# Will this change to a Trainium2 kernel pass its check?

The kernel runs 3 model parts in a row (sana, mpt1b, qwenmoe) on the 8 cores of one Trainium2 chip. It is written with Tile and Bass and kept as a source tree under src/, which a build step joins into one file. The check builds it, runs it in the instruction-level simulator with the race detector on, and compares the outputs with a reference. The source before the change passes.

## The change

~~~diff
--- a/src/common/consts.py
+++ b/src/common/consts.py
@@ -34,7 +34,7 @@
         pairs.append((rows[at + full:at + full + 1, 0:rest], vec[full * P:][None, :]))
         spots.append((name, at, full + 1))
         at += full + 1
-    kit.stream.load(rows, [], pairs)
+    kit.stream.load(rows, pairs, queue=kit.nc.scalar)
     cols = kit.mem.place("block_cols", [P, at], F32)
     for name, first, n in spots:
         kit.live[name] = cols[:, first:first + n]
--- a/src/mpt1b/loads.py
+++ b/src/mpt1b/loads.py
@@ -10,15 +10,15 @@
     live, ins = kit.live, kit.ins
     live["wqkv_m"] = w = kit.mem.place("wqkv_m", [P, 3, cfg.STEPS, cfg.OWN], BF16)
     kit.stream.load(w, [(w[:, j].rearrange("p (c j) n -> p c (j n)", j=2), pairs_of(ins[f"mpt1b_w_{x}"])) for j, x in enumerate("qkv")])
-def projection(kit):
+def projection(kit, after):
     kit.live["wo_m"] = wo = kit.mem.place("wo_m", [P, cfg.STEPS, cfg.OWN], BF16)
-    kit.stream.load(wo, [(wo[:], steps_of(kit.ins["mpt1b_w_o"]))])
-def mlp_up(kit, after):
+    kit.stream.load(wo, [(wo[:], steps_of(kit.ins["mpt1b_w_o"]))], after=after)
+def mlp_up(kit):
     kit.live["wup_m"] = {}
     src = pairs_of(kit.ins["mpt1b_w_up"])
     for c in range(0, 8, 2):
         up = kit.mem.place("wup_m", [P, 4, cfg.HIDDEN], BF16)
-        kit.stream.load(up, [(up[:].rearrange("p (c j) n -> p c (j n)", j=2), src[:, c:c + 2, :])], after=after, short=True)
+        kit.stream.load(up, [(up[:].rearrange("p (c j) n -> p c (j n)", j=2), src[:, c:c + 2, :])], short=True)
         kit.live["wup_m"] |= {2 * c + s: up[:, s, :] for s in range(4)}
 def mlp_down(kit):
     kit.live["wdn_m"] = {}
--- a/src/mpt1b/order.py
+++ b/src/mpt1b/order.py
@@ -35,18 +35,20 @@
         mlp.normalize(kit, 1)
         mlp.statistics(kit, 2)
         mlp.normalize(kit, 2)
-def products(kit, shared, load, send, later):
+def products(kit, shared, send, later, fill):
     live, mem = kit.live, kit.mem
     live |= {"hid_m": {}, "hidT_m": {}}
     live["recv_m"] = {i: mem.place("recv_m", [P, 8, cfg.OWN], BF16) for i in range(cfg.TILES)}
     live["y1"] = kit.nc.dram_tensor("y1_all", [cfg.TILES * P, cfg.WIDTH], BF16)
     with kit.exchange.block("out", [*(x[:] for x in live["recv_m"].values()), live["y1"][:, :], *shared], 11):
-        load(kit, mlp.up(kit, 0, 0))
+        mlp.up(kit, 0, 0)
         mlp.up(kit, 0, 1)
         mlp.turn(kit, 0, 0)
         mlp.up(kit, 1, 0)
         mlp.turn(kit, 0, 1)
+        fill(kit, range(0, 4))
         mlp.down(kit, 0)
+        fill(kit, range(4, 8))
         mlp.up(kit, 1, 1)
         mlp.turn(kit, 1, 0)
         send(kit, 0)
--- a/src/qwenmoe/loads.py
+++ b/src/qwenmoe/loads.py
@@ -3,13 +3,13 @@
 from src.qwenmoe import config as cfg
 def columns(ins):
     return [("g_a_q", ins["qwenmoe_g_a"], cfg.STEPS)]
-def projections(kit, after):
+def projections(kit):
     live, mem, ins = kit.live, kit.mem, kit.ins
     live["wqkv_q"] = w = mem.place("wqkv_q", [P, 3, cfg.STEPS, cfg.OWN], BF16)
     live["brow_q"] = b = mem.place("brow_q", [1, 3 * cfg.OWN], BF16)
     live["turn_q"] = t = mem.place("turn_q", [cfg.SEQS, 2, 64], BF16)
     n = cfg.OWN
-    kit.stream.load(w, [(w[:, j], ins[f"qwenmoe_w_{x}"].rearrange("(p t) n -> p t n", p=P)) for j, x in enumerate("qkv")], after=after)
+    kit.stream.load(w, [(w[:, j], ins[f"qwenmoe_w_{x}"].rearrange("(p t) n -> p t n", p=P)) for j, x in enumerate("qkv")])
     kit.stream.load(b, [], [(b[:, j * n:(j + 1) * n], ins[f"qwenmoe_b_{x}"][None, :]) for j, x in enumerate("qkv")])
     kit.stream.load(t, [], [(t[:, j, :], ins[f"qwenmoe_{x}"][:, :].to_broadcast([cfg.SEQS, 64])) for j, x in enumerate(("cos", "sin"))])
     live["diag_q"] = d = mem.place("diag_q", [P, cfg.PAIRS, cfg.PAIRS], BF16)
--- a/src/qwenmoe/plan.py
+++ b/src/qwenmoe/plan.py
@@ -1,6 +1,6 @@
 SPANS = {
     "wqkv_q": ("outer", 0, 24576, 1), "diag_q": ("outer", 24576, 2048, 1), "brow_q": ("outer", 26624, 1536, 1), "turn_q": ("outer", 28160, 256, 1),
-    "v_q": ("proj", 0, 8192, 2), "kT_q": ("acts", 36864, 16448, 1), "k_q": ("early", 0, 8192, 2), "wo_q": ("up", 0, 8192, 1),
+    "v_q": ("proj", 0, 8192, 2), "kT_q": ("acts", 36864, 16448, 1), "k_q": ("proj", 0, 8192, 2), "wo_q": ("up", 0, 8192, 1),
     "parts_q": ("proj", 28672, 4096, 1), "x_q": ("acts", 8192, 4096, 1), "pick": ("const", 1504, 32, 1),
     "h_q": ("turn", 0, 4096, 1), "y2_q": ("turn", 4096, 4096, 1), "hT_q": ("turn", 8192, 512, 1), "vrow_q": ("turn", 8704, 512, 1),
     "turned_q": ("turn", 9216, 1024, 1), "turn_a": ("turn", 10240, 1024, 1), "turn_b": ("turn", 11264, 1024, 1),
--- a/src/sana/loads.py
+++ b/src/sana/loads.py
@@ -20,6 +20,8 @@
         kit.live[name] = cols[:, k, :]
     kit.stream.load(raw, [], pairs)
     return lambda: kit.nc.vector.tensor_copy(out=cols[:], in_=raw[:])
+def begin(kit):
+    kit.live |= {"x": {}, "wkv": {}, "wq": {}}
 def row_load(kit, i, queue=None):
     kit.live["x"][i] = x = kit.mem.place("x_s", [P, cfg.WIDTH], BF16)
     kit.stream.load(x, [(x[:], kit.ins["sana_x"][i * P:(i + 1) * P, :])], queue=queue)
@@ -33,10 +35,6 @@
     if last:
         out += [(dst[0:64, b - a, :], w[b * P:cfg.WIDTH, cols]), (dst[64:65, b - a, :], bias[None, cols])]
     return out
-def first_rows(kit):
-    kit.live |= {"x": {}, "wkv": {}, "wq": {}}
-    row_load(kit, 0, kit.nc.scalar)
-    row_load(kit, 1, kit.nc.scalar)
 def keys_values(kit):
     live, mem = kit.live, kit.mem
     for c, chunk in enumerate(CHUNKS):
--- a/src/sana/order.py
+++ b/src/sana/order.py
@@ -2,9 +2,11 @@
 from src.common.kit import ACT, BF16, F32, P
 from src.sana import config as cfg, heads, ln_in, loads, mlp
 def first_half(kit, next_load):
-    loads.first_rows(kit)
+    loads.begin(kit)
+    loads.row_load(kit, 0, kit.nc.scalar)
     consts.identity(kit)
     turn_columns = consts.block_columns(kit, loads.first_columns(kit.ins))
+    loads.row_load(kit, 1, kit.nc.scalar)
     loads.keys_values(kit)
     consts.build(kit)
     evac.load_table(kit, ACT.Gelu_apprx_tanh)
@@ -12,21 +14,22 @@
     heads.begin(kit)
     ln_in.stats(kit, 0, range(5))
     ln_in.finish(kit, 0)
-    turn_columns()
     for i in range(cfg.TILES):
         more = i + 1 < cfg.TILES
         if more:
             ln_in.stats(kit, i + 1, range(0, 2))
         ln_in.apply(kit, i)
+        if i == 0:
+            turn_columns()
         ln_in.turn(kit, i)
         if more:
             ln_in.stats(kit, i + 1, range(2, 5))
             ln_in.finish(kit, i + 1)
-        if i == 0:
+        if i == 1:
             loads.queries(kit)
+        if i == 2:
             loads.residuals(kit)
             loads.mix_share(kit)
-        if i == 1:
             own_columns = loads.own_columns(kit, ("g_m", "b_m"))
             loads.row_share(kit, "wup", "sana_w_mup", "sana_b_mup")
             loads.row_share(kit, "wdn", "sana_w_mdown", "sana_b_mdown")
@@ -43,7 +46,7 @@
     live["stat"] = {i: mem.place("stat_all", [P, 8, 6], F32) for i in cfg.ORDER}
     mlp.add_ones(kit, live["h2_all"])
     return [live["mix_all"][:], live["h2_all"][:], *(x[:] for x in live["stat"].values())]
-def mixes(kit, fill):
+def mixes(kit):
     a, b, c, d = cfg.ORDER
     heads.keys_values_out(kit, cfg.TILES - 1)
     with kit.exchange.block("mix", buffers(kit), 12):
@@ -57,12 +60,11 @@
             (heads.mix, b), (heads.turn_queries, c), (heads.queries, d), (heads.send_mix, b),
             (heads.mix, c), (heads.turn_queries, d), (heads.send_mix, c), (heads.mix, d), (heads.send_mix, d),
             (mlp.project, a), (mlp.project, b), (mlp.statistics, a), (mlp.project, c), (mlp.normalize, a), (mlp.statistics, b),
-            (fill[0], range(0, 2)),
-            (mlp.project, d), (mlp.normalize, b), (mlp.up, a), (mlp.statistics, c), (mlp.normalize, c), (fill[0], range(2, 4)),
+            (mlp.project, d), (mlp.normalize, b), (mlp.up, a), (mlp.statistics, c), (mlp.normalize, c),
             (mlp.up, b), (mlp.statistics, d), (mlp.normalize, d),
         ):
             stage(kit, i)
-def products(kit, next_shared, next_rows, fill):
+def products(kit, next_shared, next_rows):
     live, mem = kit.live, kit.mem
     live["hid_all"] = hid = mem.place("hidall_s", [P, cfg.TILES, cfg.STEPS, P], BF16)
     a, b, c, d = cfg.ORDER
@@ -73,7 +75,7 @@
             (mlp.down_start, a), (mlp.up_out, d), (mlp.down, a),
             (mlp.down_start, b), (mlp.down, b), (next_rows[0], a),
             (mlp.down_start, c), (mlp.down, c), (next_rows[1], a), (next_rows[0], b),
-            (mlp.down_start, d), (mlp.down, d), (next_rows[1], b), (next_rows[0], c), (fill[0], range(4, 8)), (next_rows[1], c),
+            (mlp.down_start, d), (mlp.down, d), (next_rows[1], b), (next_rows[0], c), (next_rows[1], c),
         ):
             stage(kit, i)
 
--- a/src/schedule.py
+++ b/src/schedule.py
@@ -9,29 +9,25 @@
     with kit.tc.manual_schedule(engines=ENGINES):
         stages(kit)
 def stages(kit):
-    sana.first_half(kit, early_weights)
+    sana.first_half(kit, mpt_loads.attention)
     columns = consts.columns(kit, mpt_loads.columns(kit.ins) + qwen_loads.columns(kit.ins)), mpt_loads.slopes(kit)
+    sana.mixes(kit)
+    sana.products(kit, mpt_attention.begin(kit), (mpt_attention.statistics, mpt_attention.normalize))
     for finish in columns:
         finish()
-    keys = (qwen_loads.turn_keys,)
-    qwen_loads.cached(kit, "k")
-    sana.mixes(kit, keys)
-    sana.products(kit, mpt_attention.begin(kit), (mpt_attention.statistics, mpt_attention.normalize), keys)
-    mpt_loads.mlp_up(kit, kit.live["turned"])
+    mpt_loads.projection(kit, kit.live["turned"])
+    mpt_loads.mlp_up(kit)
     mpt_loads.mlp_down(kit)
     mpt.attention(kit)
     shared = qwen.begin(kit)
     kit.live["y0"] = y0 = kit.nc.dram_tensor("y0_all", [sana_config.ROWS, sana_config.WIDTH], BF16)
-    mpt.products(kit, [*shared, y0[:, :]], qwen_weights, send_y0, [qwen.ln_in, qwen.qkv, first_output, qwen.attend, qwen.project])
-def early_weights(kit):
-    mpt_loads.attention(kit)
-    mpt_loads.projection(kit)
-def qwen_weights(kit, after):
-    qwen_loads.projections(kit, after)
-    qwen_loads.cached(kit, "v")
+    qwen_loads.cached(kit, "k")
+    qwen_loads.projections(kit)
+    mpt.products(kit, [*shared, y0[:, :]], send_y0, [qwen.ln_in, qwen.qkv, first_output, qwen.attend, qwen.project], qwen_loads.turn_keys)
 def send_y0(kit, i):
     sana_mlp.send_y0(kit, i)
 def first_output(kit):
+    qwen_loads.cached(kit, "v")
     qwen_loads.output(kit)
     for i in range(sana_config.TILES):
         sana_mlp.store(kit, i)
~~~

## Review

The diff alters one load in src/common/consts.py: the rows staged by block_columns move to the scalar queue, and pairs shift into another argument position. It also moves turn_columns and the finish calls later. Which tiles does this file place, and what do columns and block_columns return for the later calls?

~~~text
$ cat -n src/common/consts.py | sed -n '1,75p'
1	from concourse.masks import make_identity
2	from src.common import transpose
3	from src.common.kit import ALU, BF16, F32, P
4	def identity(kit):
5	    kit.live["ident"] = ident = kit.mem.place("ident", [P, P], BF16)
6	    make_identity(kit.nc, ident[:])
7	    kit.live["power"] = power = kit.mem.place("power", [P, 1], F32)
8	    kit.nc.gpsimd.memset(power[:], -0.5)
9	def build(kit):
10	    nc, live = kit.nc, kit.live
11	    live["ones"] = ones = kit.mem.place("ones", [P, P], BF16)
12	    nc.gpsimd.memset(ones[:], 1.0)
13	    live["mask"] = mask = kit.mem.place("mask", [P, P], BF16)
14	    nc.gpsimd.memset(mask[:], 0.0)
15	    for b in range(4):
16	        nc.gpsimd.memset(mask[32 * b:32 * b + 32, 32 * b:32 * b + 32], 1.0)
17	def columns(kit, vectors):
18	    width = sum(n for _, _, n in vectors)
19	    raw, cols = kit.mem.place("cols_raw", [P, width], BF16), kit.mem.place("cols", [P, width], F32)
20	    pairs, at = [], 0
21	    for name, vec, n in vectors:
22	        pairs.append((raw[:, at:at + n], vec.rearrange("(p n) -> p n", n=n)))
23	        kit.live[name] = cols[:, at:at + n]
24	        at += n
25	    kit.stream.load(raw, [], pairs)
26	    return lambda: kit.nc.vector.tensor_copy(out=cols[:], in_=raw[:])
27	def block_columns(kit, vectors):
28	    rows = kit.mem.place("rows", [P, P], BF16)
29	    kit.nc.gpsimd.memset(rows[:], 0.0)
30	    pairs, spots, at = [], [], 0
31	    for name, vec in vectors:
32	        full, rest = vec.shape[0] // P, vec.shape[0] % P
33	        pairs.append((rows[at:at + full, :], vec[0:full * P].rearrange("(r c) -> r c", c=P)))
34	        pairs.append((rows[at + full:at + full + 1, 0:rest], vec[full * P:][None, :]))
35	        spots.append((name, at, full + 1))
36	        at += full + 1
37	    kit.stream.load(rows, [], pairs)
38	    cols = kit.mem.place("block_cols", [P, at], F32)
39	    for name, first, n in spots:
40	        kit.live[name] = cols[:, first:first + n]
41	    def turn():
42	        bank = transpose.blocks(kit, [rows[:]])
43	        kit.nc.vector.tensor_copy(out=cols[:], in_=bank[:, 0, 0:at])
44	    return turn
~~~

columns publishes slices of cols under live names at once (line 23), but only the returned function at line 26 fills cols. The diff now calls finish after sana.products, which runs mpt_attention.normalize through next_rows. Which vectors do the columns lists name, and which lines read those names, such as g_a_m or slopes?

~~~text
$ grep -rnE 'g_a_|b_a_|slope|cols_raw|block_cols|"cols"|"rows"|def columns|own_columns' src
src/mpt1b/plan.py:3:    "slope": ("const", 1440, 8, 1), "slope_raw": ("const", 1472, 4, 1),
src/mpt1b/attention.py:12:        nc.vector.tensor_scalar(alibi[:, h, :], gap[:], live["slope"][:, h:h + 1], None, op0=ALU.mult)
src/mpt1b/attention.py:28:    rows.turn_and_send(kit, h[:], live["hT_m"][:, row_tile - cfg.FIRST], "tr2", live["g_a_m"], pairs=True)
src/mpt1b/loads.py:3:def columns(ins):
src/mpt1b/loads.py:4:    return [("g_a_m", ins["mpt1b_g_a"], 2), ("g_m_m", ins["mpt1b_g_m"], 2)]
src/mpt1b/loads.py:30:def slopes(kit):
src/mpt1b/loads.py:31:    raw = kit.mem.place("slope_raw", [P, cfg.HEADS], BF16)
src/mpt1b/loads.py:32:    kit.stream.load(raw, [], [(raw[:], kit.ins["mpt1b_slope"][None, :].to_broadcast([P, cfg.HEADS]))])
src/mpt1b/loads.py:33:    kit.live["slope"] = slope = kit.mem.place("slope", [P, cfg.HEADS], F32)
src/mpt1b/loads.py:34:    return lambda: kit.nc.vector.tensor_scalar(slope[:], raw[:], -1.0, None, op0=kit.alu.mult)
src/main.py:12:        "mpt1b_g_a": vec, "mpt1b_g_m": vec, "mpt1b_slope": vec,
src/qwenmoe/attention.py:14:        gain = live["g_a_q"][:, first:first + 8].unsqueeze(2).to_broadcast([P, 8, cfg.SEQS])
src/qwenmoe/loads.py:4:def columns(ins):
src/qwenmoe/loads.py:5:    return [("g_a_q", ins["qwenmoe_g_a"], cfg.STEPS)]
src/sana/order.py:30:            own_columns = loads.own_columns(kit, ("g_m", "b_m"))
src/sana/order.py:37:    own_columns()
src/sana/loads.py:13:def own_columns(kit, names):
src/schedule.py:13:    columns = consts.columns(kit, mpt_loads.columns(kit.ins) + qwen_loads.columns(kit.ins)), mpt_loads.slopes(kit)
src/common/arena.py:12:    ("rows", 8128),
src/common/arena.py:16:    "ident": ("const", 0, 256, 1), "mask": ("const", 256, 256, 1), "ones": ("const", 512, 256, 1), "rows": ("const", 768, 256, 1),
src/common/arena.py:17:    "block_cols": ("const", 1024, 160, 1), "cols": ("const", 1184, 160, 1), "cols_raw": ("small", 1600, 96, 1), "spare": ("const", 1408, 4, 1), "power": ("const", 1376, 4, 1),
src/common/arena.py:19:    "stat_own": ("small", 640, 32, 4), "stat_all": ("rows", 6784, 192, 7),
src/common/arena.py:21:    "x1": ("rows", 0, 1120, 4), "y0": ("rows", 4480, 576, 4),
src/common/consts.py:17:def columns(kit, vectors):
src/common/consts.py:19:    raw, cols = kit.mem.place("cols_raw", [P, width], BF16), kit.mem.place("cols", [P, width], F32)
src/common/consts.py:28:    rows = kit.mem.place("rows", [P, P], BF16)
src/common/consts.py:38:    cols = kit.mem.place("block_cols", [P, at], F32)
~~~

The columns lists name g_a_m, g_m_m and g_a_q; src/mpt1b/attention.py line 28 passes g_a_m to rows.turn_and_send, and line 12 multiplies by slope. The open hazard is a read of cols or slope before the moved finish. Which functions hold lines 12 and 28, and are they the begin, statistics and normalize that the diff runs inside sana.products?

~~~text
$ cat -n src/mpt1b/attention.py | sed -n '1,60p'
1	from src.common import evac, matmul, norm, rows, softmax, transpose
2	from src.common.kit import ALU, BF16, F32, P
3	from src.mpt1b import config as cfg
4	N = cfg.OWN
5	def biases(kit):
6	    nc, mem, live = kit.nc, kit.mem, kit.live
7	    n = cfg.TILES * P
8	    gap = mem.place("gap", [P, n], F32)
9	    nc.gpsimd.iota(gap[:], pattern=[[-1, n]], base=n - P, channel_multiplier=1, allow_small_or_imprecise_dtypes=True)
10	    live["alibi"] = alibi = mem.place("alibi", [P, cfg.HEADS, n], F32)
11	    for h in range(cfg.HEADS):
12	        nc.vector.tensor_scalar(alibi[:, h, :], gap[:], live["slope"][:, h:h + 1], None, op0=ALU.mult)
13	        nc.gpsimd.affine_select(out=alibi[:, h, :], in_=alibi[:, h, :], pattern=[[-1, n]], compare_op=ALU.is_ge,
14	                                fill=cfg.MASKED, base=n - P, channel_multiplier=1)
15	def begin(kit):
16	    live, mem = kit.live, kit.mem
17	    live["hT_m"] = hT = mem.place("hT_m", [P, cfg.TILES, cfg.STEPS, P], BF16)
18	    live["stat_y0"] = {i + cfg.FIRST: mem.place("stat_all", [P, 8, 6], F32) for i in range(cfg.TILES)}
19	    live["kT_m"] = mem.place("kT_m", [P, cfg.HEADS, cfg.TILES * P], BF16)
20	    live["v_m"] = mem.place("v_m", [P, cfg.TILES, N], BF16)
21	    live |= {"qk_m": {}, "qT_m": {}, "p_m": {}, "ab_m": {}, "ln1_m": {}}
22	    return [hT[:], *(x[:] for x in live["stat_y0"].values())]
23	def statistics(kit, row_tile):
24	    kit.live["ln1_m"][row_tile] = norm.finish(kit, kit.live["stat_y0"][row_tile][:], cfg.EPS)
25	def normalize(kit, row_tile):
26	    live = kit.live
27	    h = rows.normalized(kit, live["y0_own"][row_tile][:, 0:N], live["ln1_m"][row_tile])
28	    rows.turn_and_send(kit, h[:], live["hT_m"][:, row_tile - cfg.FIRST], "tr2", live["g_a_m"], pairs=True)
29	def qkv(kit, i, part=range(cfg.STEPS)):
30	    live, mem, nc = kit.live, kit.mem, kit.nc
31	    hT, w = live["hT_m"], live["wqkv_m"]
32	    if part[0] == 0:
33	        live["ab_m"][i] = mem.bank("ab", [P, 2 * N]), mem.bank("c", [P, N])
34	    ab, c = live["ab_m"][i]
35	    for s in part:
36	        edge = dict(start=s == 0, stop=s == cfg.STEPS - 1)
37	        nc.tensor.matmul(ab[:], lhsT=hT[:, i, s, :], rhs=w[:, 0:2, s, :], **edge)
38	        nc.tensor.matmul(c[:], lhsT=hT[:, i, s, :], rhs=w[:, 2, s, :], **edge)
39	    if part[-1] == cfg.STEPS - 1:
40	        live["qk_m"][i] = qk = mem.place("qk_m", [P, 2 * N], BF16)
41	        evac.copy(kit, qk[:], ab[:], "dve")
42	        evac.copy(kit, live["v_m"][:, i, :], c[:], "act")
43	def turn_qk(kit, i):
44	    live = kit.live
45	    bank = transpose.blocks(kit, [live["qk_m"][i][:, b * P:(b + 1) * P] for b in range(4)], "tr2")
46	    live["qT_m"][i] = qT = kit.mem.place("qT_m", [P, cfg.HEADS, P], BF16)
47	    evac.copy(kit, qT[:], bank[:, 0:2, :], "act")
48	    evac.copy(kit, live["kT_m"][:, :, i * P:(i + 1) * P], bank[:, 2:4, :], "dve")
49	def scores(kit, i):
50	    live, mem, nc = kit.live, kit.mem, kit.nc
51	    n, full = (i + 1) * P, cfg.TILES * P
52	    for h in range(cfg.HEADS):
53	        bank = mem.bank("s", [P, n])
54	        nc.tensor.matmul(bank[:], lhsT=live["qT_m"][i][:, h, :], rhs=live["kT_m"][:, h, 0:n], start=True, stop=True)
55	        s = mem.place("s_m", [P, full], F32)
56	        nc.vector.scalar_tensor_tensor(s[:, :n], bank[:], cfg.SCALE, live["alibi"][:, h, full - n:], op0=ALU.mult, op1=ALU.add)
57	        live["p_m"][i, h] = softmax.rows(kit, s[:, :n], P)
58	def values(kit, i):
59	    live, mem = kit.live, kit.mem
60	    mixed = mem.place("mixed_m", [P, cfg.HEADS, P], BF16)
~~~

The same grep gave plan.py and arena.py as the places of the tiles, and line 28 of src/mpt1b/attention.py hands g_a_m to rows.turn_and_send. Does that helper in src/common/rows.py really read its gain argument on an engine, and which engine is it?

~~~text
$ cat -n src/common/rows.py | sed -n '1,40p'
1	from src.common import evac, norm, transpose
2	from src.common.kit import BF16, F32, P
3	def send_stats(kit, x, every):
4	    mine = norm.stats(kit, x, 1, kit.mem.place("stat_own", [P, 1, 6], F32))
5	    kit.exchange.send((every, mine[:, 0, :], "R p f -> S p R f", None))
6	def normalized(kit, x, ln):
7	    h = kit.mem.place("normal", [P, x.shape[-1]], BF16)
8	    norm.apply(kit, h[:], x, *ln)
9	    return h
10	def turn_and_send(kit, rows, every, kind="tr", scale=None, bias=None, pairs=False):
11	    rest = rows.shape[-1] - 2 * P
12	    parts = [slice(0, 2 * P, 2), slice(1, 2 * P, 2)] if pairs else [slice(0, P), slice(P, 2 * P)]
13	    parts += [slice(2 * P, 2 * P + rest)] if rest else []
14	    bank = transpose.blocks(kit, [rows[:, at] for at in parts], kind)
15	    mine = kit.mem.place("turned", [P, 3, P], BF16)
16	    if scale is None:
17	        evac.copy(kit, mine[:, 0:2, :], bank[:, 0:2, :], "dve")
18	        if rest:
19	            evac.copy(kit, mine[:rest, 2, :], bank[:rest, 2, :], "act")
20	    else:
21	        for b, engine in zip(range(len(parts)), ("act", "dve", "act")):
22	            n = rest if b == 2 else P
23	            kit.live["turned"] = evac.affine(kit, mine[:n, b, :], bank[:n, b, :], scale[:n, b:b + 1], bias and bias[:n, b:b + 1], engine)
24	    moves = [(every[:, 0:16, :].rearrange("p (c j) r -> p c j r", j=2), mine[:, 0:2, :], "R p j f -> S p R j f", None)]
25	    if rest:
26	        moves.append((every[0:4 * rest, 16:18, :], mine[:rest, 2, :], "R (p h) f -> S (R p) h f", {"h": 2}))
27	    kit.exchange.send(*moves)
~~~

rows.py line 23 gives scale to evac.affine on act and dve, so mpt1b normalize reads cols, while the diff fills cols only after sana.products. Still open are other failures: the spaces shared by k_q, v_q and wqkv_q, the scalar queue, and stream.load arguments. Where are place, load, cached, turn_keys, affine and the region rules defined?

~~~text
$ grep -rnE 'def (place|bank|load|cached|turn_keys|affine|block|send|output|projections|release|early|write|queries|residuals|turn_columns)\b|"(proj|outer|early|small)", [0-9]+|\("(proj|outer|early|small|up|acts|const)", [0-9]+\),' src
src/mpt1b/plan.py:2:    "wqkv_m": ("proj", 0, 24576, 1), "wo_m": ("proj", 24576, 8192, 1), "wdn_m": ("early", 0, 8192, 4), "wup_m": ("up", 0, 8192, 4),
src/mpt1b/plan.py:4:    "kT_m": ("outer", 10112, 1536, 1), "v_m": ("outer", 11648, 1536, 1), "qk_m": ("outer", 13184, 1024, 2),
src/mpt1b/plan.py:5:    "qT_m": ("outer", 15232, 512, 2), "mixed_m": ("outer", 16256, 512, 2),
src/mpt1b/plan.py:6:    "s_m": ("outer", 20224, 1536, 2), "soft_e": ("outer", 23296, 768, 2), "soft_p": ("outer", 24832, 768, 2), "pT_m": ("outer", 26368, 768, 2),
src/mpt1b/plan.py:7:    "gap": ("outer", 27904, 1536, 1),
src/mpt1b/plan.py:8:    "hT_m": ("early", 18432, 12288, 1), "mixall_m": ("acts", 0, 12288, 1), "h2all_m": ("acts", 12288, 12288, 1), "alibi": ("acts", 55296, 3072, 1),
src/mpt1b/plan.py:9:    "hid_m": ("acts", 24576, 2048, 2), "hidT_m": ("acts", 28672, 2048, 3), "part_m": ("acts", 0, 4096, 2), "recv_m": ("proj", 16384, 4096, 3),
src/qwenmoe/plan.py:2:    "wqkv_q": ("outer", 0, 24576, 1), "diag_q": ("outer", 24576, 2048, 1), "brow_q": ("outer", 26624, 1536, 1), "turn_q": ("outer", 28160, 256, 1),
src/qwenmoe/plan.py:3:    "v_q": ("proj", 0, 8192, 2), "kT_q": ("acts", 36864, 16448, 1), "k_q": ("early", 0, 8192, 2), "wo_q": ("up", 0, 8192, 1),
src/qwenmoe/plan.py:4:    "parts_q": ("proj", 28672, 4096, 1), "x_q": ("acts", 8192, 4096, 1), "pick": ("const", 1504, 32, 1),
src/qwenmoe/loads.py:6:def projections(kit, after):
src/qwenmoe/loads.py:17:def cached(kit, name):
src/qwenmoe/loads.py:24:def turn_keys(kit, groups):
src/qwenmoe/loads.py:32:def output(kit):
src/sana/plan.py:2:    "wo_s": ("outer", 0, 10080, 1), "wup_s": ("outer", 10112, 10080, 1), "wdn_s": ("outer", 20224, 10080, 1),
src/sana/plan.py:3:    "wkv_s": ("early", 0, 6912, 3), "wq_s": ("early", 20736, 3456, 3), "h2all_s": ("up", 0, 18432, 1),
src/sana/plan.py:8:    "own_raw": ("small", 1952, 32, 1), "own_cols": ("const", 1536, 32, 1), "hid": ("turn", 4032, 576, 3), "den_s": ("turn", 5760, 64, 3), "xb_s": ("turn", 8192, 4480, 1),
src/sana/loads.py:49:def queries(kit):
src/sana/loads.py:56:def residuals(kit):
src/sana/heads.py:39:def queries(kit, i):
src/common/arena.py:5:    ("const", 2048),
src/common/arena.py:6:    ("small", 2048),
src/common/arena.py:7:    ("outer", 30336),
src/common/arena.py:8:    ("proj", 32896),
src/common/arena.py:9:    ("up", 32768),
src/common/arena.py:10:    ("early", 32768),
src/common/arena.py:11:    ("acts", 58368),
src/common/arena.py:17:    "block_cols": ("const", 1024, 160, 1), "cols": ("const", 1184, 160, 1), "cols_raw": ("small", 1600, 96, 1), "spare": ("const", 1408, 4, 1), "power": ("const", 1376, 4, 1),
src/common/arena.py:18:    "stats": ("small", 1696, 128, 2), "mv": ("small", 256, 32, 4), "rstd": ("small", 384, 32, 4), "spread": ("small", 512, 32, 4),
src/common/arena.py:19:    "stat_own": ("small", 640, 32, 4), "stat_all": ("rows", 6784, 192, 7),
src/common/arena.py:20:    "soft_top": ("small", 1344, 32, 2), "soft_sum": ("small", 1408, 32, 2), "soft_inv": ("small", 1472, 32, 2), "soft_kept": ("small", 1536, 32, 2),
src/common/arena.py:45:    def place(self, name, shape, dtype):
src/common/arena.py:52:    def bank(self, kind, shape, dtype=mybir.dt.float32):
src/common/stream.py:9:    def load(self, tile, pairs, pool=(), queue=None, after=None, short=False):
src/common/evac.py:12:def affine(kit, out, src, scale, bias, engine):
src/common/exchange.py:8:    def block(self, name, outs, sends):
src/common/exchange.py:16:    def send(self, *moves, form="repeat"):
src/build.py:158:def load(name):
src/build.py:181:    def place(name):
~~~

stream.py line 9 has load take pairs, pool and queue, so the new rows call names existing parameters, and arena.py lines 45 and 52 hold place and bank. How does place order a tile against earlier owners of its bytes?

~~~text
$ cat -n src/common/arena.py | sed -n '1,75p'
1	from concourse import mybir
2	BYTES = {mybir.dt.float32: 4, mybir.dt.bfloat16: 2, mybir.dt.int32: 4}
3	TOTAL = 212858
4	SIZES = (
5	    ("const", 2048),
6	    ("small", 2048),
7	    ("outer", 30336),
8	    ("proj", 32896),
9	    ("up", 32768),
10	    ("early", 32768),
11	    ("acts", 58368),
12	    ("rows", 8128),
13	    ("turn", 12736),
14	)
15	COMMON = {
16	    "ident": ("const", 0, 256, 1), "mask": ("const", 256, 256, 1), "ones": ("const", 512, 256, 1), "rows": ("const", 768, 256, 1),
17	    "block_cols": ("const", 1024, 160, 1), "cols": ("const", 1184, 160, 1), "cols_raw": ("small", 1600, 96, 1), "spare": ("const", 1408, 4, 1), "power": ("const", 1376, 4, 1),
18	    "stats": ("small", 1696, 128, 2), "mv": ("small", 256, 32, 4), "rstd": ("small", 384, 32, 4), "spread": ("small", 512, 32, 4),
19	    "stat_own": ("small", 640, 32, 4), "stat_all": ("rows", 6784, 192, 7),
20	    "soft_top": ("small", 1344, 32, 2), "soft_sum": ("small", 1408, 32, 2), "soft_inv": ("small", 1472, 32, 2), "soft_kept": ("small", 1536, 32, 2),
21	    "x1": ("rows", 0, 1120, 4), "y0": ("rows", 4480, 576, 4),
22	    "turned": ("turn", 0, 768, 3), "normal": ("turn", 2304, 576, 3),
23	}
24	BANK = 2048
25	BANKS = {
26	    "k": (0, 2), "v": (2, 2), "q": (0, 2), "nd": (2, 2),
27	    "mm": (0, 4), "tr": (4, 4),
28	    "ab": (0, 2), "c": (2, 1), "pv": (3, 1), "s": (4, 2), "tr2": (6, 2),
29	    "one": (4, 2), "keys": (6, 2),
30	}
31	class Arena:
32	    def __init__(self, ctx, tc, *plans):
33	        first, at = {}, 0
34	        for name, size in SIZES:
35	            first[name], at = at, at + size
36	        assert at <= TOTAL, at
37	        limit = dict(SIZES)
38	        self.spans = {}
39	        for plan in (COMMON, *plans):
40	            for name, (region, offset, size, slots) in plan.items():
41	                assert name not in self.spans and offset + (-(-size // 32) * 32) * slots <= limit[region], name
42	                self.spans[name] = (first[region] + offset, size, slots)
43	        self.pool = ctx.enter_context(tc.sbuf_pool(name="arena", bufs=1))
44	        self.psum = ctx.enter_context(tc.psum_pool(name="banks", bufs=1))
45	    def place(self, name, shape, dtype):
46	        at, size, slots = self.spans[name]
47	        need = BYTES[dtype]
48	        for n in shape[1:]:
49	            need *= n
50	        assert need <= size, (name, need, size)
51	        return self.pool.tile(list(shape), dtype, name=name, tag=name, offset=at, bufs=slots)
52	    def bank(self, kind, shape, dtype=mybir.dt.float32):
53	        first, slots = BANKS[kind]
54	        whole = self.psum.tile([128, BANK // BYTES[dtype]], dtype, name=kind, tag=kind, offset=first * BANK, bufs=slots)
55	        return shaped(whole, shape)
56	def shaped(whole, shape):
57	    n = 1
58	    for x in shape[1:]:
59	        n *= x
60	    part = whole[:shape[0], 0:n]
61	    return part if len(shape) == 2 else part.rearrange("p (a b) -> p a b", b=shape[2])
~~~

The queue is still open: stream.py line 9 defines load with pairs, pool, queue, after and short, and the diff changes which of these the rows, wo_m and wup_m loads pass. Which engine issues each kind of pair, and do after and short add an edge?

~~~text
$ cat -n src/common/stream.py | sed -n '1,45p'
1	from concourse import mybir
2	RING, POOL_RING = 14, 6
3	SHORT = 1024
4	class Stream:
5	    def __init__(self, tc):
6	        self.tc, self.nc, self.turn, self.pool_turn = tc, tc.nc, 0, 0
7	        self.ring = [tc.alloc_semaphore(f"stream{i}") for i in range(RING)]
8	        self.pool_ring = [tc.alloc_semaphore(f"pool_stream{i}") for i in range(POOL_RING)]
9	    def load(self, tile, pairs, pool=(), queue=None, after=None, short=False):
10	        if short:
11	            pairs = [(dst[:, s], src[:, s]) for dst, src in pairs for s in range(dst.shape[1])]
12	        done = {}
13	        if pairs:
14	            sem = self.ring[self.turn % RING]
15	            self.turn += 1
16	            done[sem, 16 * len(pairs)] = [tile]
17	        if pool:
18	            pool_sem = self.pool_ring[self.pool_turn % POOL_RING]
19	            self.pool_turn += 1
20	            done[pool_sem, 16 * len(pool)] = [tile]
21	        with self.tc.tile_critical(name="load", done=done):
22	            if after is not None:
23	                info = mybir.DependencyInfo(mybir.DependencyClass.Sync, mybir.DependencyReason.DATA)
24	                self.tc.add_manual_dep(self.tc.active_crit_inst, after.ins.name, info, reason="load policy")
25	            for dst, src in pairs:
26	                more = {"max_dma_last_dim": SHORT} if short else {}
27	                (queue or self.nc.sync).dma_start(out=dst, in_=src, **more).then_inc(sem, 16)
28	            for dst, src in pool:
29	                with self.nc.allow_non_contiguous_dma("vectors of a few hundred values"):
30	                    self.nc.gpsimd.dma_start(out=dst, in_=src).then_inc(pool_sem, 16)
~~~

evac.py line 12 defines affine with scale and bias as arguments, and rows.py line 23 calls it for parts on act and dve. Which instruction does each engine issue, and does it take scale, the slice of cols, as an operand that is read from SBUF?

~~~text
$ cat -n src/common/evac.py | sed -n '1,30p'
1	from concourse import mybir
2	ALU, ACT = mybir.AluOpType, mybir.ActivationFunctionType
3	def copy(kit, out, src, engine):
4	    if engine == "act":
5	        return kit.nc.scalar.copy(out=out, in_=src)
6	    return kit.nc.vector.tensor_copy(out=out, in_=src)
7	def relu(kit, out, src, engine):
8	    if engine == "act":
9	        kit.nc.scalar.activation(out, src, ACT.Relu)
10	    else:
11	        kit.nc.vector.tensor_scalar(out, src, 0.0, None, op0=ALU.max)
12	def affine(kit, out, src, scale, bias, engine):
13	    if engine == "act":
14	        return kit.nc.scalar.activation(out, src, ACT.Identity, scale=scale, bias=0.0 if bias is None else bias)
15	    if bias is None:
16	        return kit.nc.vector.tensor_scalar(out, src, scale, None, op0=ALU.mult)
17	    return kit.nc.vector.tensor_scalar(out, src, scale, bias, op0=ALU.mult, op1=ALU.add)
18	def load_table(kit, func):
19	    kit.nc.scalar.activation(kit.mem.place("spare", [1, 1], mybir.dt.float32)[:], kit.live["ident"][0:1, 0:1], func)
~~~

evac.py lines 14 and 16 take scale as the operand on scalar and vector, so normalize reads cols before the moved finish. arena.py lines 16 to 21 give cols bytes 1184 to 1344 of const, with no COMMON tile beside it overlapping. Does the products list in src/sana/order.py really run next_rows[1] as printed, and what else stands between turn_columns and its readers?

~~~text
$ cat -n src/sana/order.py | sed -n '1,80p'
1	from src.common import consts, evac
2	from src.common.kit import ACT, BF16, F32, P
3	from src.sana import config as cfg, heads, ln_in, loads, mlp
4	def first_half(kit, next_load):
5	    loads.first_rows(kit)
6	    consts.identity(kit)
7	    turn_columns = consts.block_columns(kit, loads.first_columns(kit.ins))
8	    loads.keys_values(kit)
9	    consts.build(kit)
10	    evac.load_table(kit, ACT.Gelu_apprx_tanh)
11	    ln_in.begin(kit)
12	    heads.begin(kit)
13	    ln_in.stats(kit, 0, range(5))
14	    ln_in.finish(kit, 0)
15	    turn_columns()
16	    for i in range(cfg.TILES):
17	        more = i + 1 < cfg.TILES
18	        if more:
19	            ln_in.stats(kit, i + 1, range(0, 2))
20	        ln_in.apply(kit, i)
21	        ln_in.turn(kit, i)
22	        if more:
23	            ln_in.stats(kit, i + 1, range(2, 5))
24	            ln_in.finish(kit, i + 1)
25	        if i == 0:
26	            loads.queries(kit)
27	            loads.residuals(kit)
28	            loads.mix_share(kit)
29	        if i == 1:
30	            own_columns = loads.own_columns(kit, ("g_m", "b_m"))
31	            loads.row_share(kit, "wup", "sana_w_mup", "sana_b_mup")
32	            loads.row_share(kit, "wdn", "sana_w_mdown", "sana_b_mdown")
33	            next_load(kit)
34	        if i > 0:
35	            heads.keys_values_out(kit, i - 1)
36	        heads.keys_values(kit, i)
37	    own_columns()
38	def buffers(kit):
39	    live, mem = kit.live, kit.mem
40	    live |= {"x1": {}, "hid": {}, "ln2": {}, "y0_own": {}}
41	    live["mix_all"] = mem.place("mixall_s", [P, cfg.TILES, cfg.STEPS, P], BF16)
42	    live["h2_all"] = mem.place("h2all_s", [P, cfg.TILES, cfg.STEPS, P], BF16)
43	    live["stat"] = {i: mem.place("stat_all", [P, 8, 6], F32) for i in cfg.ORDER}
44	    mlp.add_ones(kit, live["h2_all"])
45	    return [live["mix_all"][:], live["h2_all"][:], *(x[:] for x in live["stat"].values())]
46	def mixes(kit, fill):
47	    a, b, c, d = cfg.ORDER
48	    heads.keys_values_out(kit, cfg.TILES - 1)
49	    with kit.exchange.block("mix", buffers(kit), 12):
50	        heads.queries(kit, a)
51	        heads.states(kit)
52	        heads.turn_queries(kit, a)
53	        heads.queries(kit, b)
54	        mlp.residual(kit)
55	        for stage, i in (
56	            (heads.mix, a), (heads.turn_queries, b), (heads.queries, c), (heads.send_mix, a),
57	            (heads.mix, b), (heads.turn_queries, c), (heads.queries, d), (heads.send_mix, b),
58	            (heads.mix, c), (heads.turn_queries, d), (heads.send_mix, c), (heads.mix, d), (heads.send_mix, d),
59	            (mlp.project, a), (mlp.project, b), (mlp.statistics, a), (mlp.project, c), (mlp.normalize, a), (mlp.statistics, b),
60	            (fill[0], range(0, 2)),
61	            (mlp.project, d), (mlp.normalize, b), (mlp.up, a), (mlp.statistics, c), (mlp.normalize, c), (fill[0], range(2, 4)),
62	            (mlp.up, b), (mlp.statistics, d), (mlp.normalize, d),
63	        ):
64	            stage(kit, i)
65	def products(kit, next_shared, next_rows, fill):
66	    live, mem = kit.live, kit.mem
67	    live["hid_all"] = hid = mem.place("hidall_s", [P, cfg.TILES, cfg.STEPS, P], BF16)
68	    a, b, c, d = cfg.ORDER
69	    with kit.exchange.block("hid", [hid[:], *next_shared], 10):
70	        mlp.add_ones(kit, hid)
71	        for stage, i in (
72	            (mlp.up_out, a), (mlp.up, c), (mlp.up_out, b), (mlp.up, d), (mlp.up_out, c),
73	            (mlp.down_start, a), (mlp.up_out, d), (mlp.down, a),
74	            (mlp.down_start, b), (mlp.down, b), (next_rows[0], a),
75	            (mlp.down_start, c), (mlp.down, c), (next_rows[1], a), (next_rows[0], b),
76	            (mlp.down_start, d), (mlp.down, d), (next_rows[1], b), (next_rows[0], c), (fill[0], range(4, 8)), (next_rows[1], c),
77	        ):
78	            stage(kit, i)
~~~

The diff also moves turn_columns from before the row loop to after ln_in.apply of row 0, so block_columns could be read too early. Which lines of src/sana/ln_in.py read the names that block_columns publishes, in apply or in turn?

~~~text
$ cat -n src/sana/ln_in.py | sed -n '1,40p'
1	from src.common import evac, norm, transpose
2	from src.common.kit import BF16, P
3	from src.sana import config as cfg
4	def begin(kit):
5	    kit.live["hT"] = hT = kit.mem.place("hT_s", [P, cfg.STEPS, cfg.ROWS], BF16)
6	    kit.nc.gpsimd.memset(hT[64:65, 17, :], 1.0)
7	    kit.live |= {"ln1_stat": {}, "ln1": {}}
8	def stats(kit, i, part):
9	    live = kit.live
10	    live["ln1_stat"][i] = norm.stats(kit, live["x"][i][:], cfg.STAT_CHUNKS, live["ln1_stat"].get(i), part)
11	def finish(kit, i):
12	    kit.live["ln1"][i] = norm.finish(kit, kit.live["ln1_stat"][i], cfg.EPS)
13	def apply(kit, i):
14	    x = kit.live["x"][i][:]
15	    norm.apply(kit, x, x, *kit.live["ln1"][i])
16	def turn(kit, i):
17	    live, h = kit.live, kit.live["x"][i]
18	    for first in range(0, cfg.STEPS, 6):
19	        steps = range(first, first + 6)
20	        bank = transpose.blocks(kit, [h[:, s * P:min((s + 1) * P, cfg.WIDTH)] for s in steps])
21	        for b, s in enumerate(steps):
22	            n = min(P, cfg.WIDTH - s * P)
23	            evac.affine(kit, live["hT"][:n, s, i * P:(i + 1) * P], bank[:n, b, :], live["g_a"][:n, s:s + 1], live["b_a"][:n, s:s + 1], "act")
~~~

arena.py line 51 takes the tiles of place from a pool at fixed offsets, so the first writes of the moved k_q, v_q and wqkv_q are held until earlier owners of those bytes are done with, and the sync queue could block. On which queue does cached load the k_q and v_q tiles, and what frees k_q in turn_keys?

~~~text
$ cat -n src/qwenmoe/loads.py | sed -n '1,42p'
1	from src.common import evac, transpose
2	from src.common.kit import BF16, P
3	from src.qwenmoe import config as cfg
4	def columns(ins):
5	    return [("g_a_q", ins["qwenmoe_g_a"], cfg.STEPS)]
6	def projections(kit, after):
7	    live, mem, ins = kit.live, kit.mem, kit.ins
8	    live["wqkv_q"] = w = mem.place("wqkv_q", [P, 3, cfg.STEPS, cfg.OWN], BF16)
9	    live["brow_q"] = b = mem.place("brow_q", [1, 3 * cfg.OWN], BF16)
10	    live["turn_q"] = t = mem.place("turn_q", [cfg.SEQS, 2, 64], BF16)
11	    n = cfg.OWN
12	    kit.stream.load(w, [(w[:, j], ins[f"qwenmoe_w_{x}"].rearrange("(p t) n -> p t n", p=P)) for j, x in enumerate("qkv")], after=after)
13	    kit.stream.load(b, [], [(b[:, j * n:(j + 1) * n], ins[f"qwenmoe_b_{x}"][None, :]) for j, x in enumerate("qkv")])
14	    kit.stream.load(t, [], [(t[:, j, :], ins[f"qwenmoe_{x}"][:, :].to_broadcast([cfg.SEQS, 64])) for j, x in enumerate(("cos", "sin"))])
15	    live["diag_q"] = d = mem.place("diag_q", [P, cfg.PAIRS, cfg.PAIRS], BF16)
16	    kit.nc.gpsimd.memset(d[:], 0.0)
17	def cached(kit, name):
18	    live, src = kit.live, kit.ins[f"qwenmoe_{name}_past"]
19	    live[f"{name}_q"] = {}
20	    for h in range(cfg.HEADS):
21	        tile = kit.mem.place(f"{name}_q", [P, cfg.SEQS, 2, P], BF16)
22	        kit.stream.load(tile, [(tile[:].rearrange("p b t e -> p b (t e)"), src[:, h].rearrange("b (p t) e -> p b (t e)", t=2))])
23	        live[f"{name}_q"] |= {h * cfg.SEQS + b: tile[:, b] for b in range(cfg.SEQS)}
24	def turn_keys(kit, groups):
25	    if groups[0] == 0:
26	        kit.live["kT_q"] = kit.mem.place("kT_q", [P, cfg.PAIRS, cfg.PAST + 1], BF16)
27	    keys, kT = kit.live["k_q"], kit.live["kT_q"]
28	    for g in groups:
29	        bank = transpose.blocks(kit, [keys[j][:, t, :] for j in range(4 * g, 4 * g + 4) for t in (0, 1)], "keys")
30	        evac.copy(kit, kT[:, 4 * g:4 * g + 4, 0:cfg.PAST].rearrange("p j (t s) -> p j t s", t=2),
31	                  bank[:].rearrange("p (j t) s -> p j t s", t=2), "act" if g % 2 else "dve")
32	def output(kit):
33	    live, mem = kit.live, kit.mem
34	    live["wo_q"] = wo = mem.place("wo_q", [P, cfg.HEADS, cfg.WIDTH], BF16)
35	    kit.stream.load(wo, [(wo[:], kit.ins["qwenmoe_w_o"].rearrange("(h p) n -> p h n", p=P))])
~~~

The reader of cols precedes its writer in program order, so the outcome depends on whether the build refuses a read of a tile with no earlier write or the simulator meets it. Does the library hold a check for reads of uninitialized or unwritten memory, and in which files?

~~~text
$ grep -rnE '[Uu]ninit|unwritten|never written|not written|before (it is |being )?writ|no writer|read.before.write' lib/concourse
(library or docs, not printed)
~~~

The last grep showed that lib/concourse/bass_interp_rust.pyi near lines 453 to 465 has a check of uninitialized reads, on by default, that raises for unwritten bytes or bytes of another tensor. It is open whether the read of cols in normalize, ahead of its copy, is what stops the changed kernel.

## Verdict

1. The change runs the finish functions of columns after sana.products instead of before sana.mixes. consts.columns (lines 19 to 26) places cols and publishes g_a_m as a slice at once; the vector tensor_copy in its returned function fills it.
2. Before, that copy preceded sana.products in program order. Now src/sana/order.py, lines 75 and 76, runs next_rows[1], which is mpt1b normalize, for a, b and c first. Its line 28 passes g_a_m to turn_and_send; src/common/rows.py line 23 hands it as scale to evac.affine, and evac.py lines 14 and 16 read it on scalar and vector. No write of cols is ahead of these reads in program order. This should fire: src/common/arena.py line 17 puts cols at const 1184 to 1344, which no other tile of lines 16 and 17 overlaps. The simulator's check of such reads is on by default.
3. slope is read in biases, line 12, which neither begin nor the two functions passed to products call; where biases is called was not read.
4. turn_columns still precedes ln_in.turn, whose line 23 reads g_a and b_a; ln_in.apply reads neither. The hazard on block_columns is closed.
5. stream.py line 9 accepts the new arguments.
6. k_q and v_q share proj bytes 0 to 16384 with wqkv_m; turn_keys runs before v_q is placed in first_output. Queue blocking and the wqkv_q overlap in outer stay open, weighed as less likely.

Forecast: bad read.

## The check

~~~text
tile_stack_sana_mpt1b_qwenmoe.py: 30 modules, 1079 lines
E   concourse.bass_interp.WorkerFailure: Worker process crashed during simulation: 2 (exit code 1), 3 (exit code 1), 4 (exit code 1), 5 (exit code 1), 6 (exit code 1)
E   Worker 2 raised RuntimeError: Attempt to read data for sbuf tensor cols_651 (id: 52) accessed memory that's uninitialized [len(self.mem_ids) = 287]
E   caused by RuntimeError: in instruction I-1304: OpDebugInfo(OpDebugInfoData { op_name: None, tensorizer_id: None, filename: Some("tile_stack_sana_mpt1b_qwenmoe.py"), lineno: Some(206), bass_funcname: Some("common_evac__affine"), kernel_name: Some("test_tile_stack_sana_mpt1b_qwenmoe:timed_kernel"), 
E   (The other workers' errors are in this exception's `raised`, and on stderr.)
1 failed
~~~

## Finding the cause

Worker 2 stopped at affine reading cols_651 as uninitialized memory, which fits the call at rows.py line 23, though the message does not name that file. The patch is to move the finish loop in src/schedule.py ahead of sana.products. What are the exact lines there?

~~~text
$ cat -n src/schedule.py | sed -n '1,45p'
1	from concourse import mybir
2	from src.common import consts
3	from src.common.kit import BF16
4	from src.mpt1b import attention as mpt_attention, loads as mpt_loads, order as mpt
5	from src.qwenmoe import attention as qwen, loads as qwen_loads
6	from src.sana import config as sana_config, mlp as sana_mlp, order as sana
7	ENGINES = {getattr(mybir.EngineType, x) for x in ("PE", "Activation", "DVE", "Pool", "SP")}
8	def run(kit):
9	    with kit.tc.manual_schedule(engines=ENGINES):
10	        stages(kit)
11	def stages(kit):
12	    sana.first_half(kit, mpt_loads.attention)
13	    columns = consts.columns(kit, mpt_loads.columns(kit.ins) + qwen_loads.columns(kit.ins)), mpt_loads.slopes(kit)
14	    sana.mixes(kit)
15	    sana.products(kit, mpt_attention.begin(kit), (mpt_attention.statistics, mpt_attention.normalize))
16	    for finish in columns:
17	        finish()
18	    mpt_loads.projection(kit, kit.live["turned"])
19	    mpt_loads.mlp_up(kit)
20	    mpt_loads.mlp_down(kit)
21	    mpt.attention(kit)
22	    shared = qwen.begin(kit)
23	    kit.live["y0"] = y0 = kit.nc.dram_tensor("y0_all", [sana_config.ROWS, sana_config.WIDTH], BF16)
24	    qwen_loads.cached(kit, "k")
25	    qwen_loads.projections(kit)
26	    mpt.products(kit, [*shared, y0[:, :]], send_y0, [qwen.ln_in, qwen.qkv, first_output, qwen.attend, qwen.project], qwen_loads.turn_keys)
27	def send_y0(kit, i):
28	    sana_mlp.send_y0(kit, i)
29	def first_output(kit):
30	    qwen_loads.cached(kit, "v")
31	    qwen_loads.output(kit)
32	    for i in range(sana_config.TILES):
33	        sana_mlp.store(kit, i)
~~~

The verdict left queue blocking open, and the reader of slope too, the caller of biases not having been read. Which lines of src call biases and the fill hooks?

~~~text
$ grep -rnE 'biases\(|attention\.biases|fill\b|turn_keys|first_output|"turned"' src
src/mpt1b/order.py:13:        att.biases(kit)
src/mpt1b/order.py:38:def products(kit, shared, send, later, fill):
src/mpt1b/order.py:49:        fill(kit, range(0, 4))
src/mpt1b/order.py:51:        fill(kit, range(4, 8))
src/mpt1b/attention.py:5:def biases(kit):
src/mpt1b/attention.py:14:                                fill=cfg.MASKED, base=n - P, channel_multiplier=1)
src/qwenmoe/loads.py:24:def turn_keys(kit, groups):
src/schedule.py:18:    mpt_loads.projection(kit, kit.live["turned"])
src/schedule.py:26:    mpt.products(kit, [*shared, y0[:, :]], send_y0, [qwen.ln_in, qwen.qkv, first_output, qwen.attend, qwen.project], qwen_loads.turn_keys)
src/schedule.py:29:def first_output(kit):
src/common/arena.py:22:    "turned": ("turn", 0, 768, 3), "normal": ("turn", 2304, 576, 3),
src/common/rows.py:15:    mine = kit.mem.place("turned", [P, 3, P], BF16)
src/common/rows.py:23:            kit.live["turned"] = evac.affine(kit, mine[:n, b, :], bank[:n, b, :], scale[:n, b:b + 1], bias and bias[:n, b:b + 1], engine)
~~~

The mpt1b order file decides when qwen stages run after the patch, and it was changed in products. Where do biases, mlp.up, fill and the later stages stand there, and does fill run before first_output places v_q over the bytes of k_q?

~~~text
$ cat -n src/mpt1b/order.py | sed -n '1,75p'
1	from src.common import evac
2	from src.common.kit import ACT, BF16, F32, P
3	from src.mpt1b import attention as att, config as cfg, mlp
4	HALF = range(0, 8), range(8, 16)
5	def attention(kit):
6	    live, mem = kit.live, kit.mem
7	    live["mix_m"] = mix = mem.place("mixall_m", [P, cfg.TILES, cfg.STEPS, P], BF16)
8	    live["h2_m"] = h2 = mem.place("h2all_m", [P, cfg.TILES, cfg.STEPS, P], BF16)
9	    live["stat_m"] = {i: mem.place("stat_all", [P, 8, 6], F32) for i in range(cfg.TILES)}
10	    live |= {"x1_m": {}, "ln2_m": {}}
11	    with kit.exchange.block("mpt", [mix[:], h2[:], *(x[:] for x in live["stat_m"].values())], 9):
12	        evac.load_table(kit, ACT.Exp)
13	        att.biases(kit)
14	        att.qkv(kit, 0)
15	        att.turn_qk(kit, 0)
16	        att.qkv(kit, 1, HALF[0])
17	        att.scores(kit, 0)
18	        att.qkv(kit, 1, HALF[1])
19	        att.turn_qk(kit, 1)
20	        att.values(kit, 0)
21	        att.qkv(kit, 2, HALF[0])
22	        att.scores(kit, 1)
23	        att.qkv(kit, 2, HALF[1])
24	        att.turn_qk(kit, 2)
25	        att.values(kit, 1)
26	        att.scores(kit, 2)
27	        mlp.project(kit, 0)
28	        att.values(kit, 2)
29	        mlp.project(kit, 1)
30	        evac.load_table(kit, ACT.Gelu_apprx_tanh)
31	        mlp.statistics(kit, 0)
32	        mlp.project(kit, 2)
33	        mlp.normalize(kit, 0)
34	        mlp.statistics(kit, 1)
35	        mlp.normalize(kit, 1)
36	        mlp.statistics(kit, 2)
37	        mlp.normalize(kit, 2)
38	def products(kit, shared, send, later, fill):
39	    live, mem = kit.live, kit.mem
40	    live |= {"hid_m": {}, "hidT_m": {}}
41	    live["recv_m"] = {i: mem.place("recv_m", [P, 8, cfg.OWN], BF16) for i in range(cfg.TILES)}
42	    live["y1"] = kit.nc.dram_tensor("y1_all", [cfg.TILES * P, cfg.WIDTH], BF16)
43	    with kit.exchange.block("out", [*(x[:] for x in live["recv_m"].values()), live["y1"][:, :], *shared], 11):
44	        mlp.up(kit, 0, 0)
45	        mlp.up(kit, 0, 1)
46	        mlp.turn(kit, 0, 0)
47	        mlp.up(kit, 1, 0)
48	        mlp.turn(kit, 0, 1)
49	        fill(kit, range(0, 4))
50	        mlp.down(kit, 0)
51	        fill(kit, range(4, 8))
52	        mlp.up(kit, 1, 1)
53	        mlp.turn(kit, 1, 0)
54	        send(kit, 0)
55	        mlp.finish(kit, 0)
56	        send(kit, 1)
57	        mlp.up(kit, 2, 0)
58	        mlp.turn(kit, 1, 1)
59	        later[0](kit)
60	        mlp.down(kit, 1)
61	        later[1](kit)
62	        mlp.up(kit, 2, 1)
63	        mlp.turn(kit, 2, 0)
64	        send(kit, 2)
65	        mlp.finish(kit, 1)
66	        send(kit, 3)
67	        later[2](kit)
68	        mlp.turn(kit, 2, 1)
69	        mlp.down(kit, 2)
70	        later[3](kit)
71	        mlp.store(kit, 0)
72	        mlp.store(kit, 1)
73	        mlp.finish(kit, 2)
74	        mlp.store(kit, 2)
75	        later[4](kit)
~~~

In the order file biases runs at line 13 of attention, after the finish loop, and fill runs before later[2] places v_q. The schedule showed the loop at lines 16 and 17 after products. It is open whether running the finish loop between mixes and products cures the uninitialized read, and what the rest of the change then gives.

The message names cols_651, read uninitialized by an instruction of evac.affine on worker 2. consts.columns places cols, and line 23 of src/common/consts.py publishes g_a_m as a slice of it; the copy returned at line 26 fills it. In src/schedule.py the change moved the loop that calls these functions to lines 16 and 17, after sana.products at line 15. That call runs normalize of src/mpt1b/attention.py through next_rows, whose line 28 passes g_a_m to turn_and_send, and src/common/rows.py line 23 gives it to affine as scale. The read therefore comes first in program order and finds unwritten bytes. Running the loop after sana.mixes and before sana.products puts the write first and still leaves it later than before the change.

~~~diff
--- a/src/schedule.py
+++ b/src/schedule.py
@@ -12,9 +12,9 @@
     sana.first_half(kit, mpt_loads.attention)
     columns = consts.columns(kit, mpt_loads.columns(kit.ins) + qwen_loads.columns(kit.ins)), mpt_loads.slopes(kit)
     sana.mixes(kit)
-    sana.products(kit, mpt_attention.begin(kit), (mpt_attention.statistics, mpt_attention.normalize))
     for finish in columns:
         finish()
+    sana.products(kit, mpt_attention.begin(kit), (mpt_attention.statistics, mpt_attention.normalize))
     mpt_loads.projection(kit, kit.live["turned"])
     mpt_loads.mlp_up(kit)
     mpt_loads.mlp_down(kit)
~~~

The uninitialized read of cols is likely gone, since the copy now precedes every next_rows stage in program order, and the check likely passes. Queue blocking and the overlap of wqkv_q in outer were not fully worked through and remain the likeliest source of another failure.

~~~text
tile_stack_sana_mpt1b_qwenmoe.py: 30 modules, 1079 lines
Relative error of output 0 in the simulator: 2.831e-03
Relative error of output 1 in the simulator: 4.243e-03
Relative error of output 2 in the simulator: 5.217e-03
1 passed
~~~

The fix was run again with one part left out at a time (lines of the changed kernel):
- src/schedule.py:15: needed; without it: E   AssertionError
- src/schedule.py:18: needed; without it: E   KeyError: 'hT_m'

## Why

In src/common/consts.py, columns places cols and publishes g_a_m as a slice of it at line 23, while the copy that fills cols waits in the function returned at line 26. The change moved the loop calling that function in src/schedule.py to after sana.products. Inside sana.products, next_rows[1] is normalize of src/mpt1b/attention.py; its line 28 passes g_a_m on, and evac.affine, called at src/common/rows.py line 23, reads it as scale. Worker 2 reported cols_651 as uninitialized in affine. Moving that loop alone to between sana.mixes and sana.products made the check pass, with the rest of the change kept.

In these runs, with the copy into cols issued after sana.products the check failed at a read of cols, whereas with the copy issued after sana.mixes and before sana.products, the check passed.

Read before the verdict: src/common/consts.py:1-75, src/mpt1b/attention.py:1-60, src/common/rows.py:1-40, src/common/arena.py:1-75, src/common/stream.py:1-45, src/common/evac.py:1-30, src/sana/order.py:1-80, src/sana/ln_in.py:1-40, src/qwenmoe/loads.py:1-42.
